# Will this change to a Trainium2 kernel pass its check?

The kernel runs 3 model parts in a row (persimmon, moonl, qwen317) on the 8 cores of one Trainium2 chip. It is written with Tile and Bass and kept as a source tree under src/, which a build step joins into one file. The check builds it, runs it in the instruction-level simulator with the race detector on, and compares the outputs with a reference. The source before the change passes.

## The change

~~~diff
--- a/src/common/tables.py
+++ b/src/common/tables.py
@@ -6,18 +6,20 @@
 OUT_OF_SIGHT = -1e30
 SEL = 80
 SWAP = 2 * P + 2 * SEL + 16
-def build(job):
-    nc, m = job.nc, job.mem
+def load(job):
     table = np.zeros((P, 3 * P + 2 * SEL + 16), np.float32)
     table[:, :P] = np.eye(P)
     table[:, P : 2 * P] = np.where(np.arange(P)[:, None] >= np.arange(P)[None, :], 0.0, OUT_OF_SIGHT)
     table[np.arange(P), 2 * P + SEL + np.arange(P) % 16] = 1.0
     table[np.arange(P), SWAP + (np.arange(P) ^ 32)] = 1.0
-    source = nc.inline_tensor(table, name="tables")
+    source = job.nc.inline_tensor(table, name="tables")
+    batch = Batch(job, job.act, "tables_landed")
+    batch.load(job.mem.table32[:], source[:, :])
+    job.table_landed = batch.landed()
+def cast(job):
+    m = job.mem
     job.touch(m.table32, m.table16)
-    batch = Batch(job, job.act, "tables_landed")
-    batch.load(m.table32[:], source[:, :])
-    hold(job.dve, batch.landed())
+    hold(job.dve, job.table_landed)
     job.tables_ready = job.V.tick(job.dve.tensor_copy(m.table16[:], m.table32[:]))
     job.ident = m.table16[:, :P]
     job.causal = m.table16[:, P : 2 * P]
--- a/src/persimmon/attention.py
+++ b/src/persimmon/attention.py
@@ -2,7 +2,7 @@
 from src.persimmon.config import HEAD, HEADS
 class View:
     prefix, heads, chunks, chunks_a_step = "p_", HEADS, 4, 1
-    fillers = {0: 3, 1: 2, 2: 2, 3: 2, 4: 2, 5: 1, 6: 1}
+    fillers = {0: 2, 1: 1, 4: 10, 5: 1, 6: 1}
     def __init__(self, job):
         self.job, self.mem = job, job.mem
         self.operands = [job.mem.qkT], [job.mem.v], [job.mem.wo]
--- a/src/persimmon/norm_in.py
+++ b/src/persimmon/norm_in.py
@@ -28,7 +28,7 @@
     hold(job.act, job.norm_cols_ready)
     block = lambda k: src[:].rearrange("p (c k) -> p k c", k=BLOCKS)[:, k, :]
     gain, bias = (lambda k: m.norm_cols[:, 0, k : k + 1]), (lambda k: m.norm_cols[:, 1, k : k + 1])
-    marks, _ = flip_rows(job, block, ROWS, BLOCKS, banks, out, gain, bias, (normed,))
+    marks, _ = flip_rows(job, block, ROWS, BLOCKS, banks, out, gain, bias, (normed, job.tables_ready))
     job.result([out], marks)
 def arrange(job, half):
     m, marks = job.mem, []
--- a/src/persimmon/opening.py
+++ b/src/persimmon/opening.py
@@ -15,9 +15,9 @@
                 plan.load_own_rows(job, half, j, batch)
         self.own = [[b.landed()] for b in batches]
         plan.load_inputs(job)
-        tables.build(job)
-        self.rows = Batch(job, job.act, "rows_landed")
-        plan.load_rows(job, self.rows)
+        tables.load(job)
+        self.rows, self.angles = Batch(job, job.act, "rows_landed"), Batch(job, job.act, "angles_landed")
+        plan.load_rows(job, self.rows, self.angles)
         job.act.preload_act_table_set("natural_log_exp_and_others")
         norms.constants(job)
         job.v_marks, job.qkT_marks = [None] * 6, [None] * 6
@@ -26,12 +26,13 @@
         job, m = self.job, self.mem
         normed = norm_in.norm_half(job, half, self.own[half])
         if not half:
+            tables.cast(job)
             norm_in.columns(job)
         job.pe_ready = job.tables_ready
         norm_in.flip_half(job, half, normed, m.banks[4:6] if half else m.banks[6:8])
     def spread(self, vectors):
         tables.vectors(self.job, vectors)
-        spread_rows(self.job, self.rows.landed(), self.mem.banks[2:4])
+        spread_rows(self.job, self.rows.landed(), self.angles.landed(), self.mem.banks[6:8])
         turn_tables(self.job)
     def arrange(self, half):
         marks = norm_in.arrange(self.job, half)
@@ -49,9 +50,11 @@
         self.rotation.finish(self.sets[t])
     def flip(self, t, bank):
         self.rotation.flip(t, self.sets[t], self.mem.banks[bank])
-    def projections(self, tiles):
+    def projections(self, tiles, vectors):
         for t in tiles:
             self.all(t)
+            if t == 0:
+                self.spread(vectors)
             if t == 1:
                 self.arrange(1)
             self.begin(t)
--- a/src/persimmon/plan.py
+++ b/src/persimmon/plan.py
@@ -74,7 +74,7 @@
             w = ins[f"persimmon_w_{n}"].rearrange("(p k) c -> p k c", k=16)
             ks = slice(8 * part, 8 * part + 8)
             job.wqkv_marks[part].append(load(m.wqkv[:, j, ks, :], w[:, ks, :]))
-def load_rows(job, batch):
+def load_rows(job, batch, angles):
     m, ins, at = job.mem, job.ins, 0
     job.touch(m.small_rows, m.angles)
     for n in ("b_q", "b_k", "b_v", "g_qn", "g_kn"):
@@ -82,7 +82,7 @@
         batch.load(m.small_rows[:, at : at + src.shape[1]], src)
         at += src.shape[1]
     for j, n in enumerate(("cos", "sin")):
-        batch.load(m.angles[:, j], ins[f"persimmon_{n}"].rearrange("(t p) c -> p t c", p=128))
+        angles.load(m.angles[:, j], ins[f"persimmon_{n}"].rearrange("(t p) c -> p t c", p=128))
 def load_weights(job, after):
     m, ins, load = job.mem, job.ins, job.stream.load
     job.touch(m.wo, m.wup, m.wdn)
--- a/src/persimmon/rotate.py
+++ b/src/persimmon/rotate.py
@@ -5,7 +5,7 @@
 Op, Act = mybir.AluOpType, mybir.ActivationFunctionType
 AX = mybir.AxisListType
 PARTS = ((slice(0, TURN), slice(TURN, 2 * TURN), -1.0), (slice(TURN, 2 * TURN), slice(0, TURN), 1.0))
-def spread_rows(job, landed, banks):
+def spread_rows(job, landed, angles_landed, banks):
     m, pe = job.mem, job.pe
     job.touch(m.ones, m.small_rows, m.qkv_bias, m.head_gain, *(b.pair for b in banks))
     job.ones_ready = job.V.tick(job.dve.memset(m.ones[:], 1.0))
@@ -18,11 +18,12 @@
     job.act.activation(m.qkv_bias[:, 512:], banks[1].f32[:, :256], Act.Copy)
     gains = m.head_gain[:].rearrange("p j e -> p (j e)")
     banks[1].free = job.A.tick(job.act.activation(gains, banks[1].f32[:, 256:384], Act.Copy))
-    job.spread_marks = [banks[0].free, banks[1].free, landed]
+    job.spread_marks = [banks[0].free, banks[1].free]
+    job.angles_landed = angles_landed
 def tables(job):
     m, pool, G = job.mem, job.pool, job.G
     job.touch(m.turn_a, m.turn_b, m.angles, m.head_gain)
-    hold(pool, *job.spread_marks)
+    hold(pool, *job.spread_marks, job.angles_landed)
     cos, sin = m.angles[:, 0], m.angles[:, 1]
     for j, scale in ((0, SCALE), (1, 1.0)):
         every = lambda cut: m.head_gain[:, j, cut].unsqueeze(1).broadcast_to([128, TILES, cut.stop - cut.start])
--- a/src/schedule.py
+++ b/src/schedule.py
@@ -34,9 +34,8 @@
             opening.norm(1)
         x.gather(m.first1[:], m.flipped1[:])
     with job.section():
-        opening.spread(p_plan.VECTORS + m_plan.VECTORS + q_plan.VECTORS)
         opening.arrange(0)
-        opening.projections(range(5))
+        opening.projections(range(5), p_plan.VECTORS + m_plan.VECTORS + q_plan.VECTORS)
         steps = p_attention.begin(job).tiles(range(6), sender(job))
         advance(steps, 2)
         opening.all(5)
~~~

## Review

The diff moves the cast of the table from the opening into the first half's norm, and adds job.tables_ready to the waits of flip_rows in src/persimmon/norm_in.py. Starting from that hunk: what do norm_half, columns and flip_half read and wait on, and is anything there using job.ident or job.tables_ready before tables.cast has set it?

~~~text
$ cat -n src/persimmon/norm_in.py | sed -n '1,60p'
1	from concourse import mybir
2	from src.common.flip import flip_rows
3	from src.common.norms import layer_stats
4	from src.common.order import hold
5	from src.persimmon.config import BLOCKS, EPS
6	Op, Act = mybir.AluOpType, mybir.ActivationFunctionType
7	ROWS = 48
8	ON_ACT = (2, 5, 8, 11, 14)
9	def columns(job):
10	    m = job.mem
11	    job.touch(m.norm_cols16, m.norm_cols)
12	    hold(job.dve, *job.norm_cols_marks)
13	    job.norm_cols_ready = job.V.tick(job.dve.tensor_copy(m.norm_cols[:], m.norm_cols16[:]))
14	def norm_half(job, half, arrived):
15	    m, dve = job.mem, job.dve
16	    x, out = getattr(m, f"rows{half}"), getattr(m, f"normed{half}")
17	    job.touch(x, out, m.room)
18	    hold(dve, *arrived)
19	    parts = [x[:, 512 * i : 512 * i + 512] for i in range(4)]
20	    mean, scale, ready = layer_stats(job, parts, EPS, m.room[:ROWS, :])
21	    hold(dve, ready)
22	    return job.V.tick(dve.tensor_scalar(out[:], x[:], mean, scale, Op.subtract, Op.mult))
23	def flip_half(job, half, normed, banks):
24	    m = job.mem
25	    src, out = getattr(m, f"normed{half}"), getattr(m, f"flipped{half}")
26	    job.touch(src, m.norm_cols)
27	    hold(job.dve, job.norm_cols_ready)
28	    hold(job.act, job.norm_cols_ready)
29	    block = lambda k: src[:].rearrange("p (c k) -> p k c", k=BLOCKS)[:, k, :]
30	    gain, bias = (lambda k: m.norm_cols[:, 0, k : k + 1]), (lambda k: m.norm_cols[:, 1, k : k + 1])
31	    marks, _ = flip_rows(job, block, ROWS, BLOCKS, banks, out, gain, bias, (normed,))
32	    job.result([out], marks)
33	def arrange(job, half):
34	    m, marks = job.mem, []
35	    src = getattr(m, f"first{half}")
36	    job.touch(m.hT)
37	    for k in range(BLOCKS):
38	        dst = m.hT[:, k, 384 * half : 384 * half + 384].rearrange("p (t r i) -> p r t i", t=3, r=8)
39	        part = src[:, :, k, :].rearrange("p r (t i) -> p r t i", i=16)
40	        if k in ON_ACT:
41	            marks.append(job.A.tick(job.act.activation(dst, part, Act.Copy)))
42	        else:
43	            marks.append(job.V.tick(job.dve.tensor_copy(dst, part)))
44	    job.result([src], [marks[-1], marks[-2]])
45	    return marks
~~~

Lines 9 to 32 of src/persimmon/norm_in.py show no use of job.ident or tables_ready in norm_half or columns; flip_half leaves the transposes to flip_rows from src/common/flip.py. Which lines of src/ name flip_rows, ident, tables_ready, pe_ready, causal, table16, table32, spread_marks or angles?

~~~text
$ grep -rnE 'flip_rows|\.ident\b|tables_ready|pe_ready|\.causal\b|table16|table32|spread_marks|angles\b|tables\.(build|vectors)' src
src/qwen317/enter.py:9:    job.touch(m.x3, m.h3, m.stats3, m.table16)
src/qwen317/enter.py:15:        chosen = job.ident[:, n * SOURCE : n * SOURCE + n]
src/qwen317/enter.py:31:    job.touch(m.h3, m.h3T, m.table16, m.vec_cols, bank.pair)
src/qwen317/enter.py:34:        last = pe.transpose(bank.b16[:, n * k : n * k + n], m.h3[:, 128 * k : 128 * k + 128], job.ident[:n, :n])
src/qwen317/prepare.py:7:    job.touch(m.kcache, m.table16)
src/qwen317/prepare.py:14:            last = pe.transpose(bank.b16[:, 128 * i : 128 * i + 128], src, job.ident)
src/qwen317/attend.py:13:    job.touch(m.qkr3, m.spread_q, m.kcache, m.junk3, m.stats3, m.table16, bank.pair, flip_bank.pair)
src/qwen317/attend.py:16:    flipped = job.P.tick(pe.transpose(flip_bank.b16[:, :ROWS], m.qkr3[:, 0, :], job.ident[:ROWS, :ROWS]))
src/qwen317/attend.py:45:    job.touch(m.p3, m.spread_p, m.vcache, m.mix3, m.mixr3, m.mixT3, m.v3, m.stats3, m.table16, bank.pair, flip_bank.pair)
src/qwen317/attend.py:50:        last = pe.transpose(piece, m.p3[:, 128 * j : 128 * j + 128], job.ident[:ROWS, :ROWS])
src/qwen317/attend.py:67:    flipped = job.P.tick(pe.transpose(flip_bank.b16[:, :ROWS], m.mixr3[:], job.ident[:ROWS, :ROWS]))
src/moonl/project.py:6:def widen_angles(job):
src/moonl/project.py:8:    job.touch(m.angles2, m.wide_angles)
src/moonl/project.py:12:            dst = m.wide_angles[:, j, :, 32 * part : 32 * part + 32]
src/moonl/project.py:17:    job.touch(m.turn2_0, m.turn2_1, m.wide_angles, m.table16, bank.pair)
src/moonl/project.py:21:            last = pe.transpose(bank.b16[:, 128 * t : 128 * t + 128], m.wide_angles[:, j, t, :], job.ident)
src/moonl/project.py:49:        job.touch(m.wq2, m.qnT, m.qrT, m.table16, m.turn2_0, m.turn2_1, m.qraw, m.qt, m.qx)
src/moonl/plan.py:44:    put("own_angles", (48, 2, 2, 32), BF16, 210848, (1, 7))
src/moonl/plan.py:48:    put("wide_angles", (128, 2, 5, 128), BF16, 176896, (5, 7))
src/moonl/plan.py:62:    job.touch(m.wq2, m.wkv, m.wlift, m.angles2, m.own_angles, m.odd_flag)
src/moonl/plan.py:79:            job.angle2_marks.append(load(m.own_angles[at : at + 16, half, j, :], own))
src/moonl/enter.py:2:from src.common.flip import flip_rows
src/moonl/enter.py:22:    marks, job.normed2_read = flip_rows(job, block, n, BLOCKS, banks, out, lambda k: column(job, gain, k), None, (ready,))
src/moonl/enter.py:28:    job.touch(own, m.wkv, lat, room, spin, m.own_angles, bank.pair)
src/moonl/enter.py:38:    cos, sin = m.own_angles[:n, half, 0, :], m.own_angles[:n, half, 1, :]
src/moonl/enter.py:51:    job.touch(lat, m.table16, m.vec_cols, flip_bank.pair)
src/moonl/enter.py:55:        last = pe.transpose(piece, lat[:n, 128 * k : 128 * k + 128], job.ident[:n, :n])
src/schedule.py:104:                    m_project.widen_angles(job)
src/common/flip.py:4:def flip_rows(job, block, rows, blocks, banks, out, gain, bias=None, wait=()):
src/common/flip.py:6:    job.touch(job.mem.table16)
src/common/flip.py:13:            last = pe.transpose(bank.b16[:, rows * at : rows * at + rows], block(k), job.ident[:rows, :rows])
src/common/warm.py:4:        job.touch(job.mem.table16, bank.pair)
src/common/warm.py:5:        hold(job.pe, job.tables_ready, bank.free)
src/common/warm.py:7:            job.pe.matmul(bank.f32, job.ident, job.mem.table16[:, :512], start=True, stop=True)
src/common/tables.py:17:    job.touch(m.table32, m.table16)
src/common/tables.py:19:    batch.load(m.table32[:], source[:, :])
src/common/tables.py:21:    job.tables_ready = job.V.tick(job.dve.tensor_copy(m.table16[:], m.table32[:]))
src/common/tables.py:22:    job.ident = m.table16[:, :P]
src/common/tables.py:23:    job.causal = m.table16[:, P : 2 * P]
src/common/tables.py:26:    return job.mem.table16[:, start : start + rows]
(67 lines in all)
~~~

The list, cut at 40 of 67 lines, shows that src/common/flip.py line 13 reads job.ident, and that src/common/warm.py line 5 holds the PE on job.tables_ready. The section schedule in src/schedule.py, which the diff changes: in which order do the opening and the steps of attention stand?

~~~text
$ cat -n src/schedule.py | sed -n '1,75p'
1	from src.common.attend import advance, finish
2	from src.moonl import attention as m_attention
3	from src.moonl import config as m_config
4	from src.moonl import enter as m_enter
5	from src.moonl import middle as m_middle
6	from src.moonl import mlp as m_mlp
7	from src.moonl import plan as m_plan
8	from src.moonl import project as m_project
9	from src.moonl import tail as m_tail
10	from src.persimmon import attention as p_attention
11	from src.persimmon import middle as p_middle
12	from src.persimmon import mlp as p_mlp
13	from src.persimmon import opening as p_opening
14	from src.persimmon import plan as p_plan
15	from src.persimmon import tail as p_tail
16	from src.qwen317 import attend as q_attend
17	from src.qwen317 import enter as q_enter
18	from src.qwen317 import finish as q_finish
19	from src.qwen317 import plan as q_plan
20	from src.qwen317 import prepare as q_prepare
21	from src.qwen317 import project as q_project
22	def numbered(m, name, numbers):
23	    return [getattr(m, f"{name}{i}") for i in numbers]
24	def sender(job):
25	    return lambda tile: getattr(job.mem, f"send{tile % 3}")
26	def persimmon_opening(job):
27	    m, x = job.mem, job.exchange
28	    with x.block([m.first0[:], m.first1[:]], sends=2):
29	        with job.section():
30	            opening = p_opening.Opening(job)
31	            opening.norm(0)
32	        x.gather(m.first0[:], m.flipped0[:])
33	        with job.section():
34	            opening.norm(1)
35	        x.gather(m.first1[:], m.flipped1[:])
36	    with job.section():
37	        opening.spread(p_plan.VECTORS + m_plan.VECTORS + q_plan.VECTORS)
38	        opening.arrange(0)
39	        opening.projections(range(5))
40	        steps = p_attention.begin(job).tiles(range(6), sender(job))
41	        advance(steps, 2)
42	        opening.all(5)
43	        m_plan.load_projections(job, [opening.full[5]])
44	        opening.begin(5)
45	        advance(steps, 1)
46	        opening.finish(4)
47	        opening.flip(3, 7)
48	        advance(steps, 2)
49	        opening.flip(4, 7)
50	        advance(steps, 1)
51	        opening.finish(5)
52	        advance(steps, 2)
53	        opening.flip(5, 7)
54	        opening.close(7)
55	    return opening.own, steps
56	def persimmon_attention_up(job, own, steps):
57	    m, x = job.mem, job.exchange
58	    received = numbered(m, "recv", range(6))
59	    if True:
60	        for t in range(6):
61	            if t == 4:
62	                with job.section():
63	                    advance(steps, 1)
64	                    normed = p_middle.norm_rows(job, 0, own[0], m.ring(0, 1, 7))
65	                    p_middle.flip_half(job, 0, normed, (m.banks[0], m.banks[1]))
66	                x.gather(m.gathered0[:], m.flipped0[:])
67	            with job.section():
68	                _, rows, copies = finish(steps)
69	                job.result([rows], copies)
70	            x.scatter(received[t][:], rows[:])
71	        assert next(steps, None) is None
72	        up = p_mlp.Up(job)
73	        with job.section():
74	            up.blocks(0, range(0, 1))
75	            normed = p_middle.norm_rows(job, 1, own[1], m.ring(6, 7))
~~~

In src/common/flip.py line 13 the transposes read job.ident, the table slice that tables.cast sets, and the diff adds job.tables_ready to the wait argument of flip_rows. How does flip_rows use wait, on which engine and on which block, and what frees the banks it writes, so that banks 4 to 7 can be followed afterwards?

~~~text
$ cat -n src/common/flip.py | sed -n '1,40p'
1	from concourse import mybir
2	from src.common.order import hold
3	Op, Act = mybir.AluOpType, mybir.ActivationFunctionType
4	def flip_rows(job, block, rows, blocks, banks, out, gain, bias=None, wait=()):
5	    pe, half, marks = job.pe, (blocks + 1) // 2, []
6	    job.touch(job.mem.table16)
7	    hold(pe, *wait)
8	    for which, bank in enumerate(banks):
9	        ks = range(half) if which == 0 else range(half, blocks)
10	        job.touch(bank.pair)
11	        hold(pe, bank.free)
12	        for at, k in enumerate(ks):
13	            last = pe.transpose(bank.b16[:, rows * at : rows * at + rows], block(k), job.ident[:rows, :rows])
14	        full = job.P.tick(last)
15	        hold(job.dve if which else job.act, full)
16	        for at, k in enumerate(ks):
17	            piece = bank.b16[:, rows * at : rows * at + rows]
18	            if which == 0:
19	                last = job.act.activation(out[:, k, :], piece, Act.Identity, bias=bias(k) if bias else 0.0, scale=gain(k))
20	            elif bias:
21	                last = job.dve.tensor_scalar(out[:, k, :], piece, gain(k), bias(k), Op.mult, Op.add)
22	            else:
23	                last = job.dve.tensor_scalar(out[:, k, :], piece, gain(k), None, Op.mult)
24	        bank.free = (job.V if which else job.A).tick(last)
25	        marks.append(bank.free)
26	    return marks, full
~~~

Line 7 of src/common/flip.py makes the PE hold on both waits, ahead of the transposes of line 13, and bank.free guards each bank; schedule lines 31 to 40 place both norms ahead of the projections. The wait pair now has normed and tables_ready, both from V.tick. What does hold, imported on line 2 from src/common/order.py, do with two marks of one counter?

~~~text
$ cat -n src/common/order.py | sed -n '1,70p'
1	from typing import NamedTuple
2	class Mark(NamedTuple):
3	    sem: object
4	    n: int
5	class Clock:
6	    def __init__(self, tc, name):
7	        self.sem, self.n = tc.alloc_semaphore(name), 0
8	    def tick(self, inst):
9	        inst.then_inc(self.sem, 1)
10	        self.n += 1
11	        return Mark(self.sem, self.n)
12	def hold(engine, *marks):
13	    for m in marks:
14	        if m is not None:
15	            engine.wait_ge(m.sem, m.n)
16	class Ring:
17	    def __init__(self, items):
18	        self.items, self.k = list(items), 0
19	    def next(self):
20	        self.k += 1
21	        return self.items[(self.k - 1) % len(self.items)]
22	class Slot:
23	    def __init__(self, t):
24	        self.t, self.free = t, None
~~~

Lines 12 to 15 of src/common/order.py show that hold adds one counting wait per mark, so two marks of one clock are both met. Hazards now open: bytes of table32 shared while its cast comes after the norm, the wait for angles now that they have a batch of their own, and banks 6 and 7 in spread. From the plan.py hunk: where do table32, room, small_rows, angles and the loads lie?

~~~text
$ cat -n src/persimmon/plan.py | sed -n '1,80p'
1	import concourse.bass as bass
2	from src.common import attend
3	from src.common.arena import BF16, F32
4	EIGHT = ("core_a", "core_b", "hbm")
5	SHARDS = {
6	    **{f"persimmon_w_{n}": (None, EIGHT) for n in ("q", "k", "v", "up")},
7	    **{f"persimmon_b_{n}": (EIGHT,) for n in ("q", "k", "v", "up")},
8	    **{f"persimmon_w_{n}": (EIGHT, None) for n in ("o", "down")},
9	}
10	VECTORS = [f"persimmon_{n}" for n in ("g_m", "b_m", "b_up")]
11	def place(mem):
12	    put = mem.place
13	    put("first0", (128, 8, 16, 48), BF16, 0, (0, 0))
14	    put("first1", (128, 8, 16, 48), BF16, 12288, (0, 0))
15	    put("gathered0", (128, 8, 16, 48), BF16, 24576, (1, 4))
16	    put("gathered1", (128, 8, 16, 48), BF16, 36864, (1, 4))
17	    put("hT", (128, 16, 768), BF16, 24576, (0, 0))
18	    for i in range(6):
19	        put(f"recv{i}", (128, 2048), BF16, 4096 * i, (1, 11))
20	    put("wqkv", (128, 3, 16, 256), BF16, 49152, (0, 0))
21	    put("wup", (128, 16, 1024), BF16, 73728, (0, 4))
22	    put("wdn", (128, 8, 2048), BF16, 106496, (0, 6))
23	    put("wo", (128, 2, 2048), BF16, 139264, (0, 2))
24	    put("qkT", (128, 4, 768), BF16, 147456, (1, 2))
25	    put("v", (128, 6, 256), BF16, 153600, (0, 2))
26	    put("hidT", (128, 8, 6, 128), BF16, 139264, (3, 6))
27	    for i in range(2):
28	        put(f"qk{i}", (128, 8, 64), F32, 156672 + 2048 * i, (0, 0))
29	        put(f"turned{i}", (128, 8, 64), F32, 160768 + 2048 * i, (0, 0))
30	        put(f"squares{i}", (128, 8, 64), F32, 164864 + 2048 * i, (0, 0))
31	        put(f"crossed{i}", (128, 8, 32), F32, 168960 + 1024 * i, (0, 0))
32	        put(f"qkr{i}", (128, 512), BF16, 171008 + 1024 * i, (0, 0))
33	        put(f"qk_sums{i}", (128, 16), F32, 192256 + 64 * i, (0, 0))
34	    put("turn_a", (128, 6, 2, 64), F32, 186112, (0, 0))
35	    put("turn_b", (128, 6, 2, 32), F32, 189184, (0, 0))
36	    put("angles", (128, 2, 6, 16), BF16, 177792, (0, 0))
37	    put("head_gain", (128, 2, 64), F32, 183744, (0, 0))
38	    put("small_rows", (1, 896), BF16, 184256, (0, 0))
39	    put("norm_cols16", (128, 2, 16), BF16, 179968, (0, 0))
40	    put("norm_cols", (128, 2, 16), F32, 180032, (0, 0))
41	    put("qkv_bias", (128, 768), BF16, 190720, (0, 0))
42	    put("normed0", (48, 2048), BF16, 147456, (0, 0))
43	    put("normed1", (48, 2048), BF16, 173056, (0, 0))
44	    put("table32", (128, 560), F32, 181248, (0, 0))
45	    put("vec_rows", (128, 128), BF16, 183488, (0, 0))
46	    put("res0", (48, 2048), F32, 156672, (1, 5))
47	    put("res1", (48, 2048), F32, 164864, (1, 7))
48	    for i in range(2):
49	        put(f"relu{i}", (128, 384), F32, 151552 + 1536 * i, (3, 4))
50	    attend.place(mem, "p_", 173056, (1, 2))
51	    for i in range(3):
52	        put(f"send{i}", (128, 2048), BF16, 181248 + 4096 * i, (1, 10))
53	    put("flipped0", (128, 16, 48), BF16, 193536, (0, 4))
54	    put("flipped1", (128, 16, 48), BF16, 195072, (0, 4))
55	    put("rows0", (48, 2048), BF16, 196608, (0, 11))
56	    put("rows1", (48, 2048), BF16, 200704, (0, 11))
57	    for t in range(6):
58	        put(f"page{t}", (128, 2048), BF16, 49152 + 4096 * t, (9, 9))
59	    put("table16", (128, 560), BF16, 204800, (0, 11))
60	    put("vec_cols", (128, 128), F32, 205920, (0, 11))
61	    put("bias_rows", (33, 2048), BF16, 206432, (0, 7))
62	    put("ones", (33, 128), BF16, 211776, (0, 7))
63	    put("room", (128, 32), F32, 210528, (0, 11))
64	    put("room2", (128, 32), F32, 210656, (0, 11))
65	    put("eps", (128, 2), F32, 210784, (0, 11))
66	def load_inputs(job):
67	    m, ins, load = job.mem, job.ins, job.stream.load
68	    job.touch(m.wqkv, m.norm_cols16)
69	    cols = ((j, ins[f"persimmon_{n}"].rearrange("(p k) -> p k", k=16)) for j, n in enumerate(("g_a", "b_a")))
70	    job.norm_cols_marks = [load(m.norm_cols16[:, j, :], src) for j, src in cols]
71	    job.wqkv_marks = [[], []]
72	    for part in range(2):
73	        for j, n in enumerate("qkv"):
74	            w = ins[f"persimmon_w_{n}"].rearrange("(p k) c -> p k c", k=16)
75	            ks = slice(8 * part, 8 * part + 8)
76	            job.wqkv_marks[part].append(load(m.wqkv[:, j, ks, :], w[:, ks, :]))
77	def load_rows(job, batch):
78	    m, ins, at = job.mem, job.ins, 0
79	    job.touch(m.small_rows, m.angles)
80	    for n in ("b_q", "b_k", "b_v", "g_qn", "g_kn"):
~~~

The opening.py hunk moves spread into projections, after all(0), and uses banks 6 and 7 in it where banks 2 and 3 stood. In which order do arrange, all, begin, finish, flip and projections in src/persimmon/opening.py stand, and which banks do they take?

~~~text
$ cat -n src/persimmon/opening.py | sed -n '1,75p'
1	from src.common import norms, tables
2	from src.common.stream import Batch
3	from src.persimmon import norm_in, plan
4	from src.persimmon.qkv import project
5	from src.persimmon.rotate import Rotation, spread_rows
6	from src.persimmon.rotate import tables as turn_tables
7	class Opening:
8	    def __init__(self, job):
9	        m = self.mem = job.mem
10	        self.job = job
11	        job.touch(m.rows0, m.rows1)
12	        batches = [Batch(job, engine, f"own_rows{half}") for half, engine in enumerate((job.sp, job.act))]
13	        for j in range(3):
14	            for half, batch in enumerate(batches):
15	                plan.load_own_rows(job, half, j, batch)
16	        self.own = [[b.landed()] for b in batches]
17	        plan.load_inputs(job)
18	        tables.build(job)
19	        self.rows = Batch(job, job.act, "rows_landed")
20	        plan.load_rows(job, self.rows)
21	        job.act.preload_act_table_set("natural_log_exp_and_others")
22	        norms.constants(job)
23	        job.v_marks, job.qkT_marks = [None] * 6, [None] * 6
24	        self.rotation, self.sets, self.full, self.flipped = Rotation(job), {}, {}, {}
25	    def norm(self, half):
26	        job, m = self.job, self.mem
27	        normed = norm_in.norm_half(job, half, self.own[half])
28	        if not half:
29	            norm_in.columns(job)
30	        job.pe_ready = job.tables_ready
31	        norm_in.flip_half(job, half, normed, m.banks[4:6] if half else m.banks[6:8])
32	    def spread(self, vectors):
33	        tables.vectors(self.job, vectors)
34	        spread_rows(self.job, self.rows.landed(), self.mem.banks[2:4])
35	        turn_tables(self.job)
36	    def arrange(self, half):
37	        marks = norm_in.arrange(self.job, half)
38	        if half:
39	            plan.load_weights(self.job, marks[-2:])
40	            plan.load_bias_rows(self.job)
41	        self.flipped.update(dict.fromkeys(range(3 * half, 3 * half + 3), marks))
42	    def banks(self, t):
43	        return (self.mem.banks[7], self.mem.banks[6]) if t == 5 else (self.mem.banks[t % 3], self.mem.banks[3 + t % 3])
44	    def all(self, t):
45	        self.full[t] = project(self.job, t, self.flipped[t], *self.banks(t))
46	    def begin(self, t):
47	        self.sets[t] = self.rotation.begin(t, self.full[t], *self.banks(t))
48	    def finish(self, t):
49	        self.rotation.finish(self.sets[t])
50	    def flip(self, t, bank):
51	        self.rotation.flip(t, self.sets[t], self.mem.banks[bank])
52	    def projections(self, tiles):
53	        for t in tiles:
54	            self.all(t)
55	            if t == 1:
56	                self.arrange(1)
57	            self.begin(t)
58	            if t:
59	                self.finish(t - 1)
60	            if t > 1:
61	                self.flip(t - 2, 6 + t % 2)
62	    def close(self, bank):
63	        tables.columns(self.job, self.mem.banks[bank])
64	        self.job.result([self.mem.hT], [self.sets[5].flipped])
~~~

table32 takes 560 times 4 bytes from 181248, so ends at 183488 where vec_rows begins, and room begins at 210528. Opening line 45 calls project before spread would now write qkv_bias and head_gain. Which lines of src/persimmon read qkv_bias, head_gain, ones_ready, spread_marks or angles, and does project from qkv.py stand among them?

~~~text
$ grep -rnE 'qkv_bias|head_gain|ones_ready|m\.ones|spread_marks|angles_landed|\.angles|small_rows|turn_a|turn_b|turn_ready|pe_ready|^def |free' src/persimmon
src/persimmon/norm_in.py:9:def columns(job):
src/persimmon/norm_in.py:14:def norm_half(job, half, arrived):
src/persimmon/norm_in.py:23:def flip_half(job, half, normed, banks):
src/persimmon/norm_in.py:33:def arrange(job, half):
src/persimmon/tail.py:4:def rows_out(job, tiles, banks):
src/persimmon/tail.py:8:    job.touch(res, m.ones, m.bias_rows)
src/persimmon/tail.py:9:    hold(job.pe, job.bias_row_marks[1], job.ones_ready)
src/persimmon/tail.py:10:    bias = m.ones[32:33, :], m.bias_rows[32:33, :]
src/persimmon/tail.py:15:def pages(job):
src/persimmon/opening.py:30:        job.pe_ready = job.tables_ready
src/persimmon/mlp.py:19:            hold(pe, bank.free)
src/persimmon/mlp.py:26:            hold(act, full, slot.free)
src/persimmon/mlp.py:28:            bank.free = job.A.tick(act.activation(slot.t[:], bank.f32[:, :384], Act.Relu, bias=bias))
src/persimmon/mlp.py:29:            hold(dve, bank.free)
src/persimmon/mlp.py:32:            slot.free = job.V.tick(dve.tensor_tensor(out, src, src, Op.mult))
src/persimmon/mlp.py:33:        self.ready = slot.free
src/persimmon/mlp.py:36:def down(job, tile, out, banks, wait, chunks=range(WIDTH // 512)):
src/persimmon/plan.py:11:def place(mem):
src/persimmon/plan.py:34:    put("turn_a", (128, 6, 2, 64), F32, 186112, (0, 0))
src/persimmon/plan.py:35:    put("turn_b", (128, 6, 2, 32), F32, 189184, (0, 0))
src/persimmon/plan.py:37:    put("head_gain", (128, 2, 64), F32, 183744, (0, 0))
src/persimmon/plan.py:38:    put("small_rows", (1, 896), BF16, 184256, (0, 0))
src/persimmon/plan.py:41:    put("qkv_bias", (128, 768), BF16, 190720, (0, 0))
src/persimmon/plan.py:66:def load_inputs(job):
src/persimmon/plan.py:77:def load_rows(job, batch):
src/persimmon/plan.py:79:    job.touch(m.small_rows, m.angles)
src/persimmon/plan.py:82:        batch.load(m.small_rows[:, at : at + src.shape[1]], src)
src/persimmon/plan.py:85:        batch.load(m.angles[:, j], ins[f"persimmon_{n}"].rearrange("(t p) c -> p t c", p=128))
src/persimmon/plan.py:86:def load_weights(job, after):
src/persimmon/plan.py:95:def load_own_rows(job, half, j, batch):
src/persimmon/plan.py:99:def load_bias_rows(job):
src/persimmon/attention.py:25:def begin(job):
src/persimmon/middle.py:10:def norm_rows(job, half, own, banks):
src/persimmon/middle.py:14:    job.touch(res, rows, m.room2, m.ones, m.bias_rows)
src/persimmon/middle.py:15:    hold(job.pe, job.bias_row_marks[0], job.ones_ready)
src/persimmon/middle.py:17:    bias = m.ones[0:1, :], m.bias_rows[0:1, :]
src/persimmon/middle.py:25:def flip_half(job, half, normed, banks):
src/persimmon/rotate.py:8:def spread_rows(job, landed, banks):
src/persimmon/rotate.py:10:    job.touch(m.ones, m.small_rows, m.qkv_bias, m.head_gain, *(b.pair for b in banks))
src/persimmon/rotate.py:11:    job.ones_ready = job.V.tick(job.dve.memset(m.ones[:], 1.0))
(72 lines in all)
~~~

The cut list of 40 of 72 lines stopped at src/persimmon/rotate.py line 11 and did not show whether project in qkv.py reads qkv_bias. Which waits and bank frees does spread_rows in rotate.py set on banks 6 and 7, what does tables read, and in which order do begin and finish wait on the outputs?

~~~text
$ cat -n src/persimmon/rotate.py | sed -n '1,80p'
1	from concourse import mybir
2	from src.common.norms import inverse_root
3	from src.common.order import Ring, hold
4	from src.persimmon.config import EPS, HEAD, SCALE, TILES, TURN
5	Op, Act = mybir.AluOpType, mybir.ActivationFunctionType
6	AX = mybir.AxisListType
7	PARTS = ((slice(0, TURN), slice(TURN, 2 * TURN), -1.0), (slice(TURN, 2 * TURN), slice(0, TURN), 1.0))
8	def spread_rows(job, landed, banks):
9	    m, pe = job.mem, job.pe
10	    job.touch(m.ones, m.small_rows, m.qkv_bias, m.head_gain, *(b.pair for b in banks))
11	    job.ones_ready = job.V.tick(job.dve.memset(m.ones[:], 1.0))
12	    hold(pe, job.ones_ready, landed)
13	    pe.matmul(banks[0].f32, m.ones[:1, :], m.small_rows[:, :512], start=True, stop=True)
14	    full = job.P.tick(pe.matmul(banks[1].f32[:, :384], m.ones[:1, :], m.small_rows[:, 512:], start=True, stop=True))
15	    hold(job.dve, full)
16	    banks[0].free = job.V.tick(job.dve.tensor_copy(m.qkv_bias[:, :512], banks[0].f32))
17	    hold(job.act, full)
18	    job.act.activation(m.qkv_bias[:, 512:], banks[1].f32[:, :256], Act.Copy)
19	    gains = m.head_gain[:].rearrange("p j e -> p (j e)")
20	    banks[1].free = job.A.tick(job.act.activation(gains, banks[1].f32[:, 256:384], Act.Copy))
21	    job.spread_marks = [banks[0].free, banks[1].free, landed]
22	def tables(job):
23	    m, pool, G = job.mem, job.pool, job.G
24	    job.touch(m.turn_a, m.turn_b, m.angles, m.head_gain)
25	    hold(pool, *job.spread_marks)
26	    cos, sin = m.angles[:, 0], m.angles[:, 1]
27	    for j, scale in ((0, SCALE), (1, 1.0)):
28	        every = lambda cut: m.head_gain[:, j, cut].unsqueeze(1).broadcast_to([128, TILES, cut.stop - cut.start])
29	        rest = slice(2 * TURN, HEAD)
30	        for to, other, sign in PARTS:
31	            pool.tensor_tensor(m.turn_a[:, :, j, to], cos, every(to), Op.mult)
32	            last = G.tick(pool.tensor_tensor(m.turn_b[:, :, j, to], sin, every(other), Op.mult))
33	            hold(pool, last)
34	            last = G.tick(pool.tensor_scalar(m.turn_b[:, :, j, to], m.turn_b[:, :, j, to], sign * scale, None, Op.mult))
35	        last = G.tick(pool.tensor_copy(m.turn_a[:, :, j, rest], every(rest)))
36	        if scale != 1.0:
37	            hold(pool, last)
38	            last = G.tick(pool.tensor_scalar(m.turn_a[:, :, j, :], m.turn_a[:, :, j, :], scale, None, Op.mult))
39	    job.turn_ready = last
40	class Scratch:
41	    def __init__(self, m, i):
42	        self.qk, self.turned, self.squares = (getattr(m, f"{n}{i}") for n in ("qk", "turned", "squares"))
43	        self.crossed, self.qkr, self.sums = (getattr(m, f"{n}{i}") for n in ("crossed", "qkr", "qk_sums"))
44	        self.squared = self.reduced = self.summed = self.flipped = self.ready = None
45	class Rotation:
46	    def __init__(self, job):
47	        self.job, self.sets = job, Ring([Scratch(job.mem, i) for i in range(2)])
48	    def begin(self, t, full, qk_bank, v_bank):
49	        job, m, s = self.job, self.job.mem, self.sets.next()
50	        dve, act, pool = job.dve, job.act, job.pool
51	        job.touch(m.qkv_bias, m.v, m.turn_a, m.turn_b, qk_bank.pair, v_bank.pair)
52	        job.touch(s.qk, s.turned, s.squares, s.crossed)
53	        hold(dve, full, s.squared, s.summed, *job.spread_marks)
54	        flat = s.qk[:].rearrange("p h e -> p (h e)")
55	        qk = qk_bank.free = job.V.tick(dve.tensor_tensor(flat, qk_bank.f32, m.qkv_bias[:, :512], Op.add))
56	        hold(act, qk, s.reduced)
57	        s.squared = job.A.tick(act.activation(s.squares[:], s.qk[:], Act.Square))
58	        v_bank.free = job.V.tick(dve.tensor_tensor(m.v[:, t, :], v_bank.f32[:, :256], m.qkv_bias[:, 512:], Op.add))
59	        job.v_marks[t] = v_bank.free
60	        four = lambda ap: ap.rearrange("p (j h) e -> p j h e", j=2)
61	        spread = lambda ap: ap.unsqueeze(2).broadcast_to([128, 2, 4, ap.shape[-1]])
62	        hold(pool, qk, job.turn_ready, s.ready)
63	        turned = job.G.tick(pool.tensor_tensor(four(s.turned[:]), four(s.qk[:]), spread(m.turn_a[:, t]), Op.mult))
64	        for to, other, _ in PARTS:
65	            crossed = four(s.crossed[:, :, to])
66	            last = job.G.tick(pool.tensor_tensor(crossed, four(s.qk[:, :, other]), spread(m.turn_b[:, t, :, to]), Op.mult))
67	        hold(pool, turned, last)
68	        both = s.turned[:, :, : 2 * TURN]
69	        s.summed = job.G.tick(pool.tensor_tensor(both, both, s.crossed[:], Op.add))
70	        return s
71	    def finish(self, s):
72	        job, dve = self.job, self.job.dve
73	        sums, scale = s.sums[:, :8], s.sums[:, 8:]
74	        job.touch(s.sums, s.qkr, s.squares, s.turned)
75	        hold(dve, s.squared)
76	        s.reduced = job.V.tick(dve.tensor_reduce(sums, s.squares[:], AX.X, Op.add))
77	        ready = inverse_root(job, scale, sums, 1.0 / HEAD, EPS, s.reduced)
78	        hold(dve, ready, s.summed, s.flipped)
79	        out = s.qkr[:].rearrange("p (h e) -> p h e", h=8)
80	        spread = scale.unsqueeze(2).broadcast_to([128, 8, HEAD])
~~~

Lines 12 to 14 of src/persimmon/rotate.py show that spread_rows holds no bank.free, and begin line 53 holds spread_marks. Open: the ACT read of bank 6 by flip_half, and the fillers without keys 2 and 3 in the attention.py hunk. Which lines look fillers or pe_ready up, and does a missing key fail?

~~~text
$ grep -rnE 'filler|pe_ready|def touch|def section|warm|class Batch|def landed|alloc_semaphore|used\.|touched|hold\(pe, \*|hold\(job\.pe, \*' src
src/qwen317/attend.py:4:from src.common.warm import keep
src/moonl/mlp.py:16:        hold(pe, *job.wgu_marks)
src/moonl/project.py:50:        hold(pe, *job.wq2_marks)
src/moonl/enter.py:29:    hold(pe, *flipped, job.wkv_mark, bank.free)
src/moonl/attention.py:7:    fillers = {-2: 4, -1: 4, 0: 3, 1: 3, 2: 2}
src/common/flip.py:7:    hold(pe, *wait)
src/common/products.py:6:    hold(pe, *wait)
src/common/stream.py:5:        self.sems = [job.tc.alloc_semaphore(f"load{i}") for i in range(depth)]
src/common/stream.py:14:class Batch:
src/common/stream.py:16:        self.engine, self.sem, self.count = engine, job.tc.alloc_semaphore(name), 0
src/common/stream.py:20:    def landed(self):
src/common/order.py:7:        self.sem, self.n = tc.alloc_semaphore(name), 0
src/common/job.py:13:        self.early, self.late = tc.alloc_semaphore("section_open"), tc.alloc_semaphore("section_result")
src/common/job.py:19:    def section(self):
src/common/job.py:27:    def touch(self, *tensors):
src/common/attend.py:4:from src.common.warm import keep
src/common/attend.py:39:            keep(self.job, self.out_banks.items[0], self.view.fillers.get(i, 0))
src/persimmon/opening.py:30:        job.pe_ready = job.tables_ready
src/persimmon/attention.py:5:    fillers = {0: 3, 1: 2, 2: 2, 3: 2, 4: 2, 5: 1, 6: 1}
src/persimmon/qkv.py:10:            hold(pe, *job.wqkv_marks[k // 8])
~~~

Line 39 of src/common/attend.py uses get with default 0, so missing keys cannot fail the lookup; the list has pe_ready on one line, a write; the body of touch was not shown. The fillers at steps 2 and 3 took a wait on bank.free with them. Which lines of src/common hold out_banks, count the Batch marks and open a section with its touched tensors?

~~~text
$ grep -rnE 'out_banks|bank\.free|early|late\b|tensors|self\.count|self\.sem\b|then_inc|keep\(|range\(count|touches|hold\(self\.pe|hold\(pe|return Mark' src/common
src/common/flip.py:7:    hold(pe, *wait)
src/common/flip.py:11:        hold(pe, bank.free)
src/common/flip.py:24:        bank.free = (job.V if which else job.A).tick(last)
src/common/flip.py:25:        marks.append(bank.free)
src/common/products.py:6:    hold(pe, *wait)
src/common/products.py:10:        hold(pe, bank.free)
src/common/products.py:16:            bank.free = job.V.tick(job.dve.tensor_copy(out[:, cut], bank.f32[:tokens, :]))
src/common/products.py:19:            bank.free = job.A.tick(job.act.activation(out[:, cut], bank.f32[:tokens, :], Act.Copy))
src/common/products.py:20:        marks.append(bank.free)
src/common/warm.py:2:def keep(job, bank, n):
src/common/warm.py:5:        hold(job.pe, job.tables_ready, bank.free)
src/common/stream.py:4:        self.job, self.depth, self.count = job, depth, 0
src/common/stream.py:7:        sp, lap, sem = self.job.sp, self.count // self.depth, self.sems[self.count % self.depth]
src/common/stream.py:11:        sp.dma_start(dst, src).then_inc(sem, 16)
src/common/stream.py:12:        self.count += 1
src/common/stream.py:13:        return Mark(sem, 16 * lap + 16)
src/common/stream.py:16:        self.engine, self.sem, self.count = engine, job.tc.alloc_semaphore(name), 0
src/common/stream.py:18:        self.engine.dma_start(dst, src).then_inc(self.sem, 16)
src/common/stream.py:19:        self.count += 1
src/common/stream.py:21:        return Mark(self.sem, 16 * self.count)
src/common/tables.py:42:    hold(job.pe, job.tables_ready, job.vec_landed, bank.free)
src/common/tables.py:45:    bank.free = job.cols_ready = job.V.tick(job.dve.tensor_copy(m.vec_cols[:, :n], bank.b16[:, :n]))
src/common/order.py:7:        self.sem, self.n = tc.alloc_semaphore(name), 0
src/common/order.py:9:        inst.then_inc(self.sem, 1)
src/common/order.py:11:        return Mark(self.sem, self.n)
src/common/fold.py:11:        hold(pe, bank.free)
src/common/fold.py:19:        bank.free = job.V.tick(dve.tensor_tensor(out[part, cut], bank.f32[part, :], base[part, cut], Op.add))
src/common/fold.py:20:        marks.append(bank.free)
src/common/job.py:13:        self.early, self.late = tc.alloc_semaphore("section_open"), tc.alloc_semaphore("section_result")
src/common/job.py:20:        self.done, self.results = {(self.early, 1): [], (self.late, 1): []}, []
src/common/job.py:22:            self.pe.nop().then_inc(self.early, 1)
src/common/job.py:25:            self.pool.nop().then_inc(self.late, 1)
src/common/job.py:27:    def touch(self, *tensors):
src/common/job.py:28:        listed = self.done[self.early, 1]
src/common/job.py:29:        for t in tensors:
src/common/job.py:32:    def result(self, tensors, marks):
src/common/job.py:33:        self.done[self.late, 1] += [t[:] for t in tensors]
src/common/attend.py:29:        self.out_banks, self.late_banks = m.ring(7), m.ring(7, 0, 1, 2, 3)
src/common/attend.py:39:            keep(self.job, self.out_banks.items[0], self.view.fillers.get(i, 0))
src/common/attend.py:48:            done = [self.output(self.out_banks) for _ in range(min(self.view.chunks_a_step, len(self.chunks)))]
(51 lines in all)
~~~

src/common/attend.py line 29 makes out_banks bank 7 alone, touch adds to the section list, and Batch lines 16 to 21 give each batch its own counter. Left is qkv.py, listed at line 10: does project hold the arrange marks of ACT on the PE, and does it read qkv_bias or banks 6 and 7?

~~~text
$ cat -n src/persimmon/qkv.py | sed -n '1,60p'
1	from src.common.order import hold
2	from src.persimmon.config import BLOCKS, COLS
3	def project(job, t, flipped, qk_bank, v_bank):
4	    m, pe = job.mem, job.pe
5	    job.touch(m.hT, m.wqkv, qk_bank.pair, v_bank.pair)
6	    hold(pe, qk_bank.free, v_bank.free)
7	    for k in range(BLOCKS):
8	        hold(pe, flipped[k])
9	        if k % 8 == 0:
10	            hold(pe, *job.wqkv_marks[k // 8])
11	        rows, first, last = m.hT[:, k, 128 * t : 128 * t + 128], k == 0, k == BLOCKS - 1
12	        pe.matmul(qk_bank.f32, rows, m.wqkv[:, 0:2, k, :], start=first, stop=last)
13	        end = pe.matmul(v_bank.f32[:, :COLS], rows, m.wqkv[:, 2, k, :], start=first, stop=last)
14	    return job.P.tick(end)
~~~

qkv.py showed that project holds both bank frees and each arrange mark on the PE, reads hT and wqkv, and does not touch qkv_bias, which closes the order of all(0) before spread and the ACT read of bank 6. Unread remain the queue in tables.vectors, the extent of the p_ attention region and the semaphore limit. Does the check confirm that the moved cast and spread keep their orders?

## Verdict

1. The change casts the table after the first norm, gives angles their own batch, runs spread after all(0) on banks 6 and 7, and alters fillers.
2. Table: the normed mark formerly followed the cast on DVE. Now flip.py line 7 holds the PE on normed and tables_ready, and order.py lines 12 to 15 wait for each. table32 spans 181248 to 183488, clear of room at 210528.
3. Batches: stream.py lines 16 to 21 give each its own semaphore. The PE holds the small rows; the pool holds angles and both spread marks before reading angles and head_gain.
4. Heaviest risk: spread_rows holds no bank.free, and flip_half(0) read bank 6 on ACT and bank 7 on DVE. The PE runs all(0) first, and qkv.py line 8 waits for every arrange mark; block 14 is an ACT mark later than the bank 6 read. The ones memset mark on DVE follows the bank 7 read. Both are ordered.
5. project on banks 0 and 3 reads no bias; begin(0) reads it after spread and holds spread_marks.
6. Fillers: get defaults to 0; out_banks is bank 7.
7. Still open, weighed as small: the queue in tables.vectors, the extent of p_ at 173056 over angles, and the semaphore limit. The angles are likely read before attention, since begin waits for turn_ready. The kernel likely passes.

Forecast: passes.

## The check

~~~text
tile_stack_persimmon_moonl_qwen317.py: 39 modules, 1836 lines
Relative error of output 0 in the simulator: 3.856e-03
Relative error of output 1 in the simulator: 5.331e-03
Relative error of output 2 in the simulator: 5.075e-03
1 passed
~~~

## What the pass rests on

The check passed with relative errors 3.856e-03, 5.331e-03 and 5.075e-03, so it confirmed the moved orders. The new wait that has most to guard is tables_ready in flip_half, since the cast now follows the normed mark on DVE and flip.py line 7 is where the PE waits. Does the kernel fail once that wait alone is taken from the call?

The mark job.tables_ready in the flip_rows call of src/persimmon/norm_in.py guards table16, which the transposes of src/common/flip.py line 13 read through job.ident. tables.cast now writes table16 on DVE after the tick that gives normed, so normed alone no longer covers it, and the first half's banks 6 and 7 are likely free at that time. Without the mark the PE can start its first transpose while the DVE copy into table16 is still pending or running.

~~~diff
--- a/src/persimmon/norm_in.py
+++ b/src/persimmon/norm_in.py
@@ -28,7 +28,7 @@
     hold(job.act, job.norm_cols_ready)
     block = lambda k: src[:].rearrange("p (c k) -> p k c", k=BLOCKS)[:, k, :]
     gain, bias = (lambda k: m.norm_cols[:, 0, k : k + 1]), (lambda k: m.norm_cols[:, 1, k : k + 1])
-    marks, _ = flip_rows(job, block, ROWS, BLOCKS, banks, out, gain, bias, (normed, job.tables_ready))
+    marks, _ = flip_rows(job, block, ROWS, BLOCKS, banks, out, gain, bias, (normed,))
     job.result([out], marks)
 def arrange(job, half):
     m, marks = job.mem, []
~~~

The build likely succeeds and the simulator likely stops in the first half's transposes, with an uninitialized read of table16 by the PE or a RaceCondition between PE and DVE on table16.

~~~text
tile_stack_persimmon_moonl_qwen317.py: 39 modules, 1836 lines
E   concourse.bass_interp.WorkerFailure: Worker process crashed during simulation: 1 (exit code 1), 2 (exit code 1), 3 (exit code 1), 4 (exit code 1), 5 (exit code 1), 6 (exit code 1), 7 (exit code 1), 8 (exit code 1)
E   Worker 1 raised RuntimeError: Attempt to read data for sbuf tensor timed_kernel/table16_164 (id: 73) accessed memory that's uninitialized [len(self.mem_ids) = 159]
E   caused by RuntimeError: in instruction I-306: OpDebugInfo(OpDebugInfoData { op_name: None, tensorizer_id: None, filename: Some("tile_stack_persimmon_moonl_qwen317.py"), lineno: Some(361), bass_funcname: Some("common_flip__flip_rows"), kernel_name: Some("test_tile_stack_persimmon_moonl_qwen317:timed_kernel"), 
E   (The other workers' errors are in this exception's `raised`, and on stderr.)
1 failed
~~~

## Why

In the changed kernel tables.cast copies table32 into table16 on DVE after norm_half(0) has ticked normed; before the change that copy came ahead of the norm. In src/common/flip.py line 7 holds the PE on the marks passed as wait, and line 13 reads table16 through job.ident. The added job.tables_ready is the tick of that copy. The changed kernel passed; with this mark alone removed, all eight workers crashed, and worker 1 reported an uninitialized read of table16 in flip_rows. The runs do not isolate the moved spread, the split angles batch or the fillers.

To carry away: in these runs the transposes called from src/persimmon/norm_in.py held when their wait included a DVE mark ticked by or after the table16 copy, and failed when the first half's wait carried only normed, ticked before that copy.

Read before the verdict: src/persimmon/norm_in.py:1-60, src/schedule.py:1-75, src/common/flip.py:1-40, src/common/order.py:1-70, src/persimmon/plan.py:1-80, src/persimmon/opening.py:1-75, src/persimmon/rotate.py:1-80, src/persimmon/qkv.py:1-60.
